# Will this change to a Trainium2 kernel pass its check?

The kernel runs 3 model parts in a row (glmedge, zamba, falcon3) on the 8 cores of one Trainium2 chip. It is written with Tile and Bass and kept as a source tree under src/, which a build step joins into one file. The check builds it, runs it in the instruction-level simulator with the race detector on, and compares the outputs with a reference. The source before the change passes.

## The change

~~~diff
--- a/src/common/pipeline.py
+++ b/src/common/pipeline.py
@@ -2,12 +2,12 @@
     def __init__(self, k):
         self.k, self.nc, self.turn = k, k.nc, 0
         self.filled, self.by_act, self.by_dve = (k.tc.alloc_semaphore(f"pipe_{name}") for name in ("filled", "by_act", "by_dve"))
-    def piece(self, products, used, evacuate=None):
+    def piece(self, products, used, evacuate=None, shared=False):
         self.turn += 1
         done = {}
         with self.k.tc.tile_critical(name=f"pipe_{self.turn}", done=done) as section:
             for bank, stationary, moving, first, last in products:
-                matmul = self.nc.tensor.matmul(bank, stationary, moving, start=first, stop=last)
+                matmul = self.nc.tensor.matmul(bank, stationary, moving, start=first, stop=last, skip_group_check=shared)
             matmul.then_inc(self.filled, 1)
             done[self.filled, 1] = used
             if evacuate:
--- a/src/glmedge/qkv.py
+++ b/src/glmedge/qkv.py
@@ -1,16 +1,22 @@
 from src.common.types import ACT, BF16, F32, KT, P
 from src.glmedge.plan import QK, V
+EACH = 4
 def project(k, g, i):
-    nc = k.nc
+    nc, pipe, factor = k.nc, k.pipe, g.factor[i]
     bank, _ = k.arena.pair("qkv")
-    for n in range(KT):
-        x = k.exchange.operand(i, n)
-        for at, w in ((slice(0, 256), g.wq), (slice(256, 384), g.wk), (slice(384, 512), g.wv)):
-            first, last = n == 0 and at.start == 0, n == KT - 1 and at.stop == 512
-            k.stream.mark = nc.tensor.matmul(bank[:, at], x, w[n], start=first, stop=last, skip_group_check=True).ins.name
-        yield 512
-    g.qk[i] = k.arena.tile(QK, [P, 384], F32, "qk", i)
-    nc.scalar.activation(g.qk[i][:], bank[:, :384], ACT.Copy, scale=g.factor[i][:])
-    g.v[i] = k.arena.tile(V, [P, P], BF16, "v", i)
-    nc.vector.tensor_scalar_mul(g.v[i][:], bank[:, 384:512], g.factor[i][:])
+    qk, v = g.qk[i], g.v[i] = k.arena.tile(QK, [P, 384], F32, "qk", i), k.arena.tile(V, [P, P], BF16, "v", i)
+    parts = ((slice(0, 256), g.wq), (slice(256, 384), g.wk), (slice(384, 512), g.wv))
+    def evacuate():
+        pipe.act(lambda: nc.scalar.activation(qk[:], bank[:, :384], ACT.Copy, scale=factor[:]))
+        pipe.dve(lambda: nc.vector.tensor_scalar_mul(v[:], bank[:, 384:512], factor[:]), after_act=1)
+        return {(pipe.by_act, 1): [qk], (pipe.by_dve, 1): [v, bank, factor]}
+    for first in range(0, KT, EACH):
+        products = [
+            (bank[:, at], k.exchange.operand(i, n), w[n], n == 0 and at.start == 0, n == KT - 1 and at.stop == 512)
+            for n in range(first, first + EACH) for at, w in parts
+        ]
+        used = [k.exchange.b[i], *(t for _, w in parts for t in w.tiles_of(first, first + EACH))]
+        last = first + EACH == KT
+        pipe.piece(products, used if last else [*used, bank], evacuate if last else None, shared=True)
+        yield 512 * EACH
 
--- a/src/glmedge/wo.py
+++ b/src/glmedge/wo.py
@@ -1,18 +1,22 @@
 from src.common.residual import ROUNDED, X1, send_turned
 from src.common.types import ALU, BF16, F32, KT, OWN, P
+EACH = 8
 def attention_out(k, g, i, side=False):
-    nc = k.nc
+    nc, pipe = k.nc, k.pipe
     bank = k.arena.wide("wo") if side else k.arena.pair("wo")[0]
-    for n in range(KT):
-        mixed = k.exchange.a[i][:, n // 2, n % 2 * P : n % 2 * P + P]
-        k.stream.mark = nc.tensor.matmul(bank[:, :OWN], mixed, g.wo[n], start=n == 0, stop=n == KT - 1).ins.name
+    rounded = g.rounded[i] = k.arena.tile(ROUNDED, [P, OWN], BF16, "x1_bf16", i)
+    x1 = g.x1[i] = k.arena.tile(X1, [P, OWN], F32, "x1", i)
+    def evacuate():
+        for out in (rounded, x1):
+            pipe.dve(lambda: nc.vector.tensor_tensor(out[:], bank[:, :OWN], g.x_own[:, i, :], ALU.add))
+        return {(pipe.by_dve, 1): [rounded], (pipe.by_dve, 2): [x1, bank, g.x_own]}
+    for first in range(0, KT, EACH):
+        mixed = lambda n: k.exchange.a[i][:, n // 2, n % 2 * P : n % 2 * P + P]
+        products = [(bank[:, :OWN], mixed(n), g.wo[n], n == 0, n == KT - 1) for n in range(first, first + EACH)]
+        used, last = [k.exchange.a[i], *g.wo.tiles_of(first, first + EACH)], first + EACH == KT
+        pipe.piece(products, used if last else [*used, bank], evacuate if last else None)
         if not side:
-            yield OWN
-    rounded = k.arena.tile(ROUNDED, [P, OWN], BF16, "x1_bf16", i)
-    nc.vector.tensor_tensor(rounded[:], bank[:, :OWN], g.x_own[:, i, :], ALU.add)
-    g.rounded[i] = rounded
-    g.x1[i] = k.arena.tile(X1, [P, OWN], F32, "x1", i)
-    nc.vector.tensor_tensor(g.x1[i][:], bank[:, :OWN], g.x_own[:, i, :], ALU.add)
+            yield OWN * EACH
 def second_norm(k, g, i):
     yield 900
     send_turned(k, i, g.rounded[i], k.vectors.own("g_m"))
--- a/src/zamba/inproj.py
+++ b/src/zamba/inproj.py
@@ -1,8 +1,10 @@
 from src.common.exchange import sums
 from src.common.norms import rstd_of_parts
-from src.common.types import ALU, BF16, F32, KT, P, WIDTH
+from src.common.tables import SILU
+from src.common.types import ACT, ALU, BF16, F32, KT, P, WIDTH
 from src.zamba.config import CHANNELS, EPS, HEADS, TAPS
 from src.zamba.plan import DIAGONAL, FACTOR_ROW, SILU_Z, TILES_U
+EACH = 4
 def factors(k, z, i):
     nc = k.nc
     factor = z.factor[i] = z.stat(i)
@@ -17,39 +19,42 @@
         nc.tensor.matmul(bank[:, :P], k.consts.ones[:], diagonal[:, part, :], start=part == 0, stop=part == 1)
     z.row[i] = k.arena.tile(FACTOR_ROW, [P, P], F32, "factor_row", i)
     nc.scalar.copy(z.row[i][:], bank[:, :P])
-def to_tokens(k, z, i, row, tiles):
-    count = tiles.stop - tiles.start
-    raw = z.u_bank[i][tiles.start // (TILES_U - 1)][:, : count * P].rearrange("p (m f) -> p m f", m=count)
+def to_tokens(k, z, i, bank, tiles):
+    count, pipe = tiles.stop - tiles.start, k.pipe
+    raw = bank[:, : count * P].rearrange("p (m f) -> p m f", m=count)
     out = z.u[:, tiles, TAPS - 1 + i * P : TAPS - 1 + i * P + P]
-    k.nc.vector.tensor_tensor(out, raw, row[:].unsqueeze(1).to_broadcast([P, count, P]), ALU.mult)
+    row = z.row[i][:].unsqueeze(1).to_broadcast([P, count, P])
+    pipe.dve(lambda: k.nc.vector.tensor_tensor(out, raw, row, ALU.mult))
+    return {(pipe.by_dve, 1): [z.u, bank, z.row[i]]}
 def project_steps_and_states(k, z, i):
-    nc = k.nc
     z.u_bank[i] = [k.arena.main(n, f"u{n}") for n in range(2)]
-    bank = z.u_bank[i][1]
+    bank, x = z.u_bank[i][1], lambda n: k.exchange.operand(i, n)
     z.steps[i] = bank[:, P : P + HEADS]
-    for n in range(KT):
-        k.stream.mark = nc.tensor.matmul(z.steps[i], k.exchange.operand(i, n), z.wdt[:, n, :], start=n == 0, stop=n == KT - 1).ins.name
-        yield 50
-    for n in range(KT):
-        k.stream.mark = nc.tensor.matmul(bank[:, :P], z.wbc[:, n, :], k.exchange.operand(i, n), start=n == 0, stop=n == KT - 1).ins.name
-        yield P
-    to_tokens(k, z, i, z.row[i], slice(TILES_U - 1, TILES_U))
+    k.pipe.piece([(z.steps[i], x(n), z.wdt[:, n, :], n == 0, n == KT - 1) for n in range(KT)], [k.exchange.b[i], z.wdt, bank])
+    yield 50 * KT
+    states = [(bank[:, :P], z.wbc[:, n, :], x(n), n == 0, n == KT - 1) for n in range(KT)]
+    k.pipe.piece(states, [k.exchange.b[i], z.wbc], lambda: to_tokens(k, z, i, bank, slice(TILES_U - 1, TILES_U)))
+    yield P * KT
 def project_values(k, z, i, tiles):
     bank = z.u_bank[i][0]
     for m in tiles:
-        for n in range(KT):
-            w = z.wval[n, m * P : m * P + P]
-            to = bank[:, m * P : m * P + P]
-            k.stream.mark = k.nc.tensor.matmul(to, w, k.exchange.operand(i, n), start=n == 0, stop=n == KT - 1).ins.name
-            yield P
-    if m == TILES_U - 2:
-        to_tokens(k, z, i, z.row[i], slice(0, TILES_U - 1))
+        w = lambda n: z.wval[n, m * P : m * P + P]
+        products = [(bank[:, m * P : m * P + P], w(n), k.exchange.operand(i, n), n == 0, n == KT - 1) for n in range(KT)]
+        used, last = [k.exchange.b[i], *z.wval.tiles], m == TILES_U - 2
+        k.pipe.piece(products, used if last else [*used, bank], (lambda: to_tokens(k, z, i, bank, slice(0, TILES_U - 1))) if last else None)
+        yield P * KT
 def project_gate(k, z, i):
-    bank = k.arena.main(2, "z")
-    for n in range(KT):
-        to = bank[:, :CHANNELS]
-        k.stream.mark = k.nc.tensor.matmul(to, k.exchange.operand(i, n), z.wz[n], start=n == 0, stop=n == KT - 1).ins.name
-        yield CHANNELS
-    z.silu_z[i] = k.arena.tile(SILU_Z, [P, CHANNELS], BF16, "silu_z", i)
-    k.tables.silu(z.silu_z[i][:], bank[:, :CHANNELS], scale=z.factor[i][:])
+    bank, factor, pipe = k.arena.main(2, "z"), z.factor[i], k.pipe
+    silu_z = k.arena.tile(SILU_Z, [P, CHANNELS], BF16, "silu_z", i)
+    def evacuate():
+        pipe.act(lambda: k.nc.scalar.activation(silu_z[:], bank[:, :CHANNELS], ACT.Silu, scale=factor[:]))
+        return {(pipe.by_act, 1): [silu_z, bank, factor]}
+    for first in range(0, KT, EACH):
+        products = [(bank[:, :CHANNELS], k.exchange.operand(i, n), z.wz[n], n == 0, n == KT - 1) for n in range(first, first + EACH)]
+        used, last = [k.exchange.b[i], *z.wz.tiles_of(first, first + EACH)], first + EACH == KT
+        if last:
+            k.tables.use(SILU)
+        pipe.piece(products, used if last else [*used, bank], evacuate if last else None)
+        yield CHANNELS * EACH
+    z.silu_z[i] = silu_z
 
--- a/src/zamba/out.py
+++ b/src/zamba/out.py
@@ -15,13 +15,12 @@
     sum_squares(nc, square[:], gated[:].rearrange("p (s c) -> p s c", s=2), partial[:, :2, :OWN])
     nc.vector.tensor_copy(sums(partial[:]), square[:].unsqueeze(1).to_broadcast([P, CORES, 1]))
 def project_out(k, z, i):
-    nc, partial, mix_t = k.nc, z.partial, z.mix_t[i]
+    pipe, partial, mix_t = k.pipe, z.partial, z.mix_t[i]
     for c in range(4):
-        bank, copy = k.arena.main(2 + c % 2, "zout"), (nc.vector.tensor_copy if c % 2 else nc.scalar.copy)
-        for m in range(4):
-            w = z.wo[m, slice(512 * c, 512 * c + 512)]
-            k.stream.mark = nc.tensor.matmul(bank[:], mix_t[:, m, :], w, start=m == 0, stop=m == 3).ins.name
-            yield 512
-        copy(partial[:, 2 * c : 2 * c + 2, :OWN], bank[:].rearrange("p (s c) -> p s c", s=2))
+        bank, out = k.arena.main(2 + c % 2, "zout"), partial[:, 2 * c : 2 * c + 2, :OWN]
+        products = [(bank[:], mix_t[:, m, :], z.wo[m, slice(512 * c, 512 * c + 512)], m == 0, m == 3) for m in range(4)]
+        evacuate = lambda: pipe.copy_out(c % 2, out, bank[:].rearrange("p (s c) -> p s c", s=2), [bank, partial])
+        pipe.piece(products, [mix_t, *z.wo.tiles], evacuate)
+        yield 512 * 4
     k.exchange.scatter(("a", i), k.exchange.a[i][:], partial[:])
 
~~~

## Review

The diff adds a shared argument to piece in src/common/pipeline.py and moves six generators onto it. How does a piece in that file increment and wait on filled, by_act and by_dve?

~~~text
$ cat -n src/common/pipeline.py | sed -n '1,60p'
1	class Pipeline:
2	    def __init__(self, k):
3	        self.k, self.nc, self.turn = k, k.nc, 0
4	        self.filled, self.by_act, self.by_dve = (k.tc.alloc_semaphore(f"pipe_{name}") for name in ("filled", "by_act", "by_dve"))
5	    def piece(self, products, used, evacuate=None):
6	        self.turn += 1
7	        done = {}
8	        with self.k.tc.tile_critical(name=f"pipe_{self.turn}", done=done) as section:
9	            for bank, stationary, moving, first, last in products:
10	                matmul = self.nc.tensor.matmul(bank, stationary, moving, start=first, stop=last)
11	            matmul.then_inc(self.filled, 1)
12	            done[self.filled, 1] = used
13	            if evacuate:
14	                done |= evacuate()
15	        self.k.stream.mark = section.name
16	    def act(self, emit):
17	        self.nc.scalar.wait_ge(self.filled, 1)
18	        emit().then_inc(self.by_act, 1)
19	    def dve(self, emit, after_act=0):
20	        self.nc.vector.wait_ge(self.filled, 1)
21	        if after_act:
22	            self.nc.vector.wait_ge(self.by_act, after_act)
23	        emit().then_inc(self.by_dve, 1)
24	    def copy_out(self, on_dve, out, bank, finished):
25	        (self.dve if on_dve else self.act)(lambda: (self.nc.vector.tensor_copy if on_dve else self.nc.scalar.copy)(out, bank))
26	        return {(self.by_dve if on_dve else self.by_act, 1): finished}
~~~

The printed lines show that each evacuation waits for filled at 1 and that the tiles in used hang on the entry (filled, 1) of done. They do not show what the critical section tells the scheduler. The diff now takes bank tiles from arena.main, arena.pair and arena.wide before the section. Where does src/common/arena.py place these tiles and when does it release them?

~~~text
$ cat -n src/common/arena.py | sed -n '1,75p'
1	from typing import NamedTuple
2	from concourse.bass import MemoryType
3	from src.common.types import BF16, F32, P
4	REGIONS = {
5	    "gate_up": 49152,
6	    "down": 24576,
7	    "qkv": 16384,
8	    "wo": 8192,
9	    "zin": 37120,
10	    "ring_a": 3 * 4128,
11	    "ring_b": 3 * 4128,
12	    "small_x": 1024,
13	    "const": 4288,
14	    "resid": 6784,
15	    "partial": 2 * 4128,
16	    "temp_a": 9216,
17	    "temp_b": 23072,
18	}
19	BANK = 2048
20	class Place(NamedTuple):
21	    region: str
22	    offset: int
23	    size: int = 0
24	    copies: int = 1
25	    def at(self, i):
26	        return START[self.region] + self.offset + (i % self.copies) * self.size
27	def starts():
28	    at, out = 0, {}
29	    for name, size in REGIONS.items():
30	        assert size % 32 == 0, name
31	        out[name] = at
32	        at += size
33	    return out
34	START = starts()
35	class Arena:
36	    MAIN, SIDE, SINGLE = (0, 2), (4,), (6, 7)
37	    def __init__(self, tc, stack):
38	        self.sbuf = stack.enter_context(tc.sbuf_pool(name="arena", bufs=1))
39	        self.psum = stack.enter_context(tc.psum_pool(name="banks", bufs=1))
40	        self.turn = {self.MAIN: 0, self.SIDE: 0, self.SINGLE: 0}
41	    def tile(self, place, shape, dtype, name, i=0):
42	        width = 4 if dtype == F32 else 2
43	        for n in shape[1:]:
44	            width *= n
45	        end = place.offset + (place.size * place.copies if place.size else width)
46	        assert end <= REGIONS[place.region] and (not place.size or width <= place.size), (name, end, width)
47	        return self.sbuf.tile(list(shape), dtype, name=f"{name}_{i}", offset=place.at(i))
48	    def _banks(self, name, slots, size, dtype):
49	        self.turn[slots] += 1
50	        at = slots[(self.turn[slots] - 1) % len(slots)] * BANK
51	        return self.psum.tile([P, size // (4 if dtype == F32 else 2)], dtype, name=name, offset=at)
52	    def pair(self, name):
53	        self.turn[self.MAIN] += 1
54	        at = self.MAIN[(self.turn[self.MAIN] - 1) % len(self.MAIN)]
55	        return [self.psum.tile([P, 512], F32, name=f"{name}_{n}", offset=(at + n) * BANK) for n in range(2)]
56	    def main(self, n, name):
57	        return self.psum.tile([P, 512], F32, name=name, offset=n * BANK)
58	    def wide(self, name):
59	        return self._banks(name, self.SIDE, 2 * BANK, F32)
60	    def single(self, name, dtype=F32):
61	        return self._banks(name, self.SINGLE, BANK, dtype)
~~~

The lines of src/common/pipeline.py do not say what done means to tile_critical, which the diff's sections all rely on. Which files and lines of the library define tile_critical and its handling of done?

~~~text
$ grep -rnE 'tile_critical|done\b.*(critical|semaphore|wait)' lib/concourse
(library or docs, not printed)
~~~

Arena.tile and main place a tile at an offset given by their arguments, and pair takes banks 0 and 1 or 2 and 3 in turn; the lines show no release rule. The grep pointed to the signature at line 849 of lib/concourse/tile_rust.pyi. What does that text say of done?

~~~text
$ cat -n lib/concourse/tile_rust.pyi | sed -n '847,926p'
(library or docs, not printed)
~~~

The diff moves the allocations at QK, V, X1, ROUNDED and SILU_Z ahead of the first yield, and Arena.tile turns each Place into an address by i modulo copies. Which offsets, sizes and copies do these and the other places of src/ have?

~~~text
$ grep -rnE 'Place\(|^from src.*plan import' src
src/schedule.py:4:from src.falcon3.plan import Falcon3
src/schedule.py:6:from src.glmedge.plan import Glmedge
src/schedule.py:8:from src.zamba.plan import Zamba
src/common/arena.py:20:class Place(NamedTuple):
src/common/stream.py:42:            at = Place(place.region, place.offset + first * columns * 2)
src/common/consts.py:4:AT = {name: Place("const", 256 * i) for i, name in enumerate(("ident", "upto", "after", "ones", "hide"))}
src/common/consts.py:5:EPSILONS = Place("const", 256 * len(AT))
src/common/vectors.py:4:RAW, TURNED, ROW, SPREAD = Place("const", 1344), Place("const", 1600), Place("const", 1728), Place("const", 2304)
src/common/vectors.py:5:PAIRS_RAW, PAIRS = Place("const", 4160), Place("const", 4192)
src/common/exchange.py:4:RING_A, RING_B = Place("ring_a", 0, 4128, 3), Place("ring_b", 0, 4128, 3)
src/common/exchange.py:5:SMALL = Place("small_x", 0)
src/common/residual.py:6:X1, ROUNDED, X2, X3 = Place("resid", 0, 1024, TILES), Place("resid", 3072, 512, TILES), Place("resid", 3072), Place("resid", 0)
src/common/residual.py:7:SENT, JUNK = Place("resid", 4608, 544, TILES), Place("resid", 6240)
src/common/residual.py:8:PARTIAL, TOTAL = Place("partial", 0, 4128, 2), Place("temp_a", 8192)
src/zamba/mix.py:4:from src.zamba.plan import DECAYED, GATED, INTER, TILES_U, VAL_DT
src/zamba/link.py:3:from src.zamba.plan import CROSS
src/zamba/inproj.py:5:from src.zamba.plan import DIAGONAL, FACTOR_ROW, SILU_Z, TILES_U
src/zamba/decay.py:3:from src.zamba.plan import DECAYS, FADE, STEPS
src/zamba/plan.py:6:WZ, WVAL, WBC, WDT, WO = Place("zin", 0), Place("zin", 16384), Place("zin", 32768), Place("zin", 36864), Place("qkv", 0)
src/zamba/plan.py:7:SKIP, FACTORS = Place("const", 3936), Place("const", 4064, 32, TILES)
src/zamba/plan.py:8:U, INTER, TAPS_D, SKIP_D = (Place("temp_b", at) for at in (0, 3872, 14592, 19712))
src/zamba/plan.py:9:VAL_T, GATED = Place("temp_b", 4896), Place("temp_b", 4896)
src/zamba/plan.py:10:PUT, GET = Place("temp_b", 5920, 256, TILES), Place("temp_b", 6688)
src/zamba/plan.py:11:VAL_DT, MIX_T, DECAYED = Place("temp_b", 6944), Place("temp_b", 6944), Place("temp_b", 7968, 1024, 2)
src/zamba/plan.py:12:STEPS, FADE, CROSS = Place("temp_b", 10016), Place("temp_b", 10016), Place("temp_b", 12064)
src/zamba/plan.py:13:FACTOR_ROW, DIAGONAL, DECAYS = Place("temp_b", 12832, 512, 2), Place("temp_b", 13856), Place("temp_b", 14368)
src/zamba/plan.py:14:SILU_Z, SMALL, STATS = Place("temp_b", 20736, 1024, 2), Place("temp_b", 22784, 32, 5), Place("temp_b", 14464, 32, 4)
src/zamba/conv.py:3:from src.zamba.plan import GET, PUT, TILES_U, VAL_T
src/zamba/out.py:6:from src.zamba.plan import MIX_T
src/glmedge/mlp.py:8:from src.glmedge.plan import FACTORS, HID, HID_T, SILU
src/glmedge/rope.py:4:from src.glmedge.plan import BY_COS, BY_SIN, Q_T, TURNED_QK
src/glmedge/plan.py:6:WQ, WK, WV = Place("qkv", 0), Place("qkv", 8192), Place("qkv", 12288)
src/glmedge/plan.py:7:WO, GATE, UP, DOWN = Place("wo", 0), Place("gate_up", 0), Place("gate_up", 24576), Place("down", 0)
src/glmedge/plan.py:8:X, X_OWN = Place("down", 0, 4096, TILES), Place("zin", 32768)
src/glmedge/plan.py:9:COS, SIN, GAIN, GAIN_RAW = (Place("const", at) for at in (3456, 3648, 3840, 3904))
src/glmedge/plan.py:10:STATS, FACTORS = Place("temp_b", 14080, 32, 16), Place("const", 4064, 32, TILES)
src/glmedge/plan.py:11:QK, TURNED_QK, BY_COS, BY_SIN = (Place("temp_b", at) for at in (0, 1536, 2304, 3072))
src/glmedge/plan.py:12:V, K_T, Q_T = Place("temp_b", 3840, 256, TILES), Place("temp_b", 4608), Place("temp_b", 5376, 512, 2)
src/glmedge/plan.py:13:PROBS, PROBS_T, MIXED = Place("temp_b", 6400, 1536, 2), Place("temp_b", 9472, 1536, 2), Place("temp_b", 12544, 512, TILES)
src/glmedge/plan.py:14:SILU, HID, HID_T = Place("temp_a", 0, 768, 2), Place("temp_a", 1536, 768, 4), Place("temp_a", 4608, 1536, 2)
(60 lines in all)
~~~

The diff's generators hold banks and tiles across yields, and arena.pair and single take their banks in turn, while main goes by its argument and wide starts at bank 4. Where in src/ is each bank taken, where are the changed generators queued, and where are qk and silu_z read?

~~~text
$ grep -rnE 'arena\.(pair|main|wide|single)|project\(|attention_out|project_(gate|values|steps|out)|g\.(qk|v|x1|rounded)\[|silu_z|\.steps\[|tiles_of|pipe\.' src
src/schedule.py:21:        loom.weave(qkv.project(k, g, i), norm, *attend)
src/schedule.py:31:    loom.weave(wo.attention_out(k, g, 0))
src/schedule.py:36:    loom.weave(wo.attention_out(k, g, 1), attend[2])
src/schedule.py:41:        yield from wo.attention_out(k, g, 2, side=True)
src/schedule.py:67:            loom.weave(inproj.project_steps_and_states(k, z, 0), turned, *sides)
src/schedule.py:68:            loom.weave(inproj.project_values(k, z, 0, (0, 1)), turned, *sides)
src/schedule.py:105:            loom.weave(inproj.project_steps_and_states(k, z, i), before, *rest)
src/schedule.py:108:            loom.weave(inproj.project_values(k, z, i, (0, 1)), before, first, *rest)
src/schedule.py:111:            loom.weave(out.project_out(k, z, i - 1), first, *rest)
src/schedule.py:116:        loom.weave(inproj.project_values(k, z, i, (2, 3)), first, *rest)
src/schedule.py:119:        loom.weave(inproj.project_gate(k, z, i), first, before, *rest)
src/schedule.py:122:    loom.weave(out.project_out(k, z, 2), *ends)
src/common/stream.py:57:    def tiles_of(self, first, last):
src/common/vectors.py:37:        bank = k.arena.single("vectors_t", BF16)[:].rearrange("p (n f) -> p n f", n=8)
src/common/vectors.py:41:        bank = k.arena.single("spread")
src/common/residual.py:11:        bank = k.arena.single("parts")
src/common/residual.py:24:    bank = k.arena.single("turned", BF16)[:].rearrange("p (n f) -> p n f", n=8)
src/zamba/mix.py:9:    bank = k.arena.single("val", BF16)
src/zamba/mix.py:16:    both = k.arena.wide("mix")
src/zamba/mix.py:30:        nc.vector.tensor_tensor(gated[:], inter[:], z.silu_z[i][:], ALU.mult)
src/zamba/mix.py:32:        nc.vector.tensor_tensor(gated[:], own, z.silu_z[i][:], ALU.mult)
src/zamba/link.py:6:    bank = k.arena.single("cross")[:].rearrange("p (j f) -> p j f", j=4)
src/zamba/chain.py:24:    while i not in z.silu_z or i not in z.cross:
src/zamba/inproj.py:15:    bank = k.arena.single("factor_row")
src/zamba/inproj.py:25:def project_steps_and_states(k, z, i):
src/zamba/inproj.py:27:    z.u_bank[i] = [k.arena.main(n, f"u{n}") for n in range(2)]
src/zamba/inproj.py:29:    z.steps[i] = bank[:, P : P + HEADS]
src/zamba/inproj.py:31:        k.stream.mark = nc.tensor.matmul(z.steps[i], k.exchange.operand(i, n), z.wdt[:, n, :], start=n == 0, stop=n == KT - 1).ins.name
src/zamba/inproj.py:37:def project_values(k, z, i, tiles):
src/zamba/inproj.py:47:def project_gate(k, z, i):
src/zamba/inproj.py:48:    bank = k.arena.main(2, "z")
src/zamba/inproj.py:53:    z.silu_z[i] = k.arena.tile(SILU_Z, [P, CHANNELS], BF16, "silu_z", i)
src/zamba/inproj.py:54:    k.tables.silu(z.silu_z[i][:], bank[:, :CHANNELS], scale=z.factor[i][:])
src/zamba/decay.py:7:    nc.vector.scalar_tensor_tensor(x[:], z.steps[i], z.factor[i][:], z.bias, ALU.mult, ALU.add)
src/zamba/decay.py:22:    bank = k.arena.wide("exponents")
src/zamba/decay.py:26:    sums = k.arena.single("sums")
src/zamba/plan.py:19:        self.put, self.get, self.decayed, self.factor, self.silu_z, self.dt, self.log = {}, {}, {}, {}, {}, {}, {}
src/zamba/conv.py:5:    bank = k.arena.single("conv")
src/zamba/out.py:10:    bank = k.arena.single("mix_t", BF16)[:].rearrange("p (n f) -> p n f", n=8)
src/zamba/out.py:17:def project_out(k, z, i):
(88 lines in all)
~~~

The stub gave only the type of done. The list of places showed QK at temp_b 0 with one copy, SILU_Z and PROBS with two, ROUNDED and X1 with one per token tile. Which page of the docs speaks of done, entry waits and tile release in a critical section?

~~~text
$ grep -rnE 'done=|tile_critical|released? (a|the|its) (tile|slot)|offset=' docs
(library or docs, not printed)
~~~

The grep listed places in src/schedule.py from line 21 to line 122 that weave the changed generators with others. Who reads qk of another token tile while a changed generator already holds its newly allocated output?

~~~text
$ cat -n src/schedule.py | sed -n '10,89p'
10	def loads(k, g, z, f):
11	    g.load_first()
12	    g.load_rest()
13	    for layer in (g, z, f):
14	        layer.load_vectors()
15	def attention_part(k, g):
16	    loom, due = k.loom, k.exchange.due
17	    loom.weave(prologue.first_norm(k, g, 0))
18	    attend = []
19	    for i in range(3):
20	        norm = Side(prologue.first_norm(k, g, i + 1) if i < 2 else iter(()))
21	        loom.weave(qkv.project(k, g, i), norm, *attend)
22	        drain(norm)
23	        if i == 0:
24	            g.load_own()
25	            k.vectors.load()
26	        attend.append(Side(attention.attend(k, g, i)))
27	    loom.until(lambda: attend[1].done, *attend[:2])
28	    loom.reach(due["a", 0])
29	    k.vectors.turn()
30	    k.stream.release(4)
31	    loom.weave(wo.attention_out(k, g, 0))
32	    norm = Side(wo.second_norm(k, g, 0))
33	    loom.until(lambda: norm.done, norm, attend[2])
34	    k.stream.release(4)
35	    loom.reach(due["a", 1], attend[2])
36	    loom.weave(wo.attention_out(k, g, 1), attend[2])
37	    norm = Side(wo.second_norm(k, g, 1))
38	    loom.until(lambda: norm.done and attend[2].done, norm, attend[2])
39	    def last_tile():
40	        yield k.exchange.left(("a", 2)) + 5000
41	        yield from wo.attention_out(k, g, 2, side=True)
42	        yield from wo.second_norm(k, g, 2)
43	    return Side(last_tile())
44	def mlp_part(k, g, z, f, last):
45	    loom = k.loom
46	    first, second = Side(mlp.factor(k, g, 0)), Side(mlp.factor(k, g, 1))
47	    loom.until(lambda: first.done, first, last)
48	    k.stream.need("gate and up")
49	    loom.stream.wait = 0
50	    loom.weave(mlp.gate_up(k, g, 0, (0, 1)), second, last)
51	    k.read_rank()
52	    z.load_weights()
53	    loom.until(lambda: last.done and second.done, second, last)
54	    z.make_constants()
55	    f.make_constants()
56	    sides, keys_0 = [], Side(keys.turn_keys(k, f, 0), 8000)
57	    for i in range(3):
58	        turned = Side(mlp.turn_hidden(k, g, i), 3000)
59	        if i < 2:
60	            loom.until(lambda: i + 1 in g.factor_m, *sides)
61	            loom.weave(mlp.gate_up(k, g, i + 1, (0,)), turned, keys_0, *sides)
62	        else:
63	            drain(keys_0)
64	            z.start()
65	            loom.until(lambda: 0 in z.row, *sides)
66	            k.stream.need("values")
67	            loom.weave(inproj.project_steps_and_states(k, z, 0), turned, *sides)
68	            loom.weave(inproj.project_values(k, z, 0, (0, 1)), turned, *sides)
69	        loom.until(lambda: turned.done, turned, *sides)
70	        k.stream.need("down")
71	        k.stream.rate = 190.0
72	        loom.weave(mlp.down(k, g, i), *sides)
73	        sides.append(Side(finished(k, g, z, i)))
74	        if i == 0:
75	            factor = Side(mlp.factor(k, g, 2))
76	            sides.append(factor)
77	        if i < 2:
78	            loom.weave(mlp.gate_up(k, g, i + 1, (1,)), keys_0, *sides)
79	    return sides
80	def finished(k, g, z, i):
81	    end = glmedge_finish.finish(k, g, i)
82	    while i not in g.x2:
83	        yield next(end)
84	    after = next(end, 0)
85	    yield k.exchange.left(("b", i)) + (4000, 9000, 5000)[i]
86	    yield from inproj.factors(k, z, i)
87	    if after:
88	        yield 1000
89	        yield from end
~~~

Lines 19 to 26 weave project(i) with the attend generator of earlier token tiles while QK has a single copy, so its old reader matters. The doc grep pointed to docs/trainium-docs/programming-models/02-tile.md, lines 48 to 65 and 118 to 160. What makes an old tile lose its bytes, allocation or first write?

~~~text
$ cat -n docs/trainium-docs/programming-models/02-tile.md | sed -n '46,66p'
(library or docs, not printed)
~~~

Lines 16 to 43 and 66 to 68 of src/schedule.py hand sides to loom.weave, and the changed qkv yields 2048 at a time in place of 512. Where do the yields of attend fall, and does src/glmedge define loom.weave or Tables?

~~~text
$ grep -rnE 'def (weave|attend|rope|turn|use|silu|tiles_of|reach|until|step|__next__|operand)|yield|\.qk\b|SILU|g\.factor|budget|weave' src/glmedge
src/glmedge/prologue.py:9:        yield 2200
src/glmedge/prologue.py:22:        yield 8 * P
src/glmedge/prologue.py:26:    total = g.factor[i] = g.stat(i)
src/glmedge/mlp.py:4:from src.common.tables import SILU as SILU_SET
src/glmedge/mlp.py:8:from src.glmedge.plan import FACTORS, HID, HID_T, SILU
src/glmedge/mlp.py:12:    yield k.exchange.left(("b", i)) + (0, 0, 6000)[i]
src/glmedge/mlp.py:13:    g.factor_m[i] = g.stat(i, place=FACTORS)
src/glmedge/mlp.py:14:    rstd_of_parts(k, g.factor_m[i][:], sums(k.exchange.b[i][:]), WIDTH, EPS)
src/glmedge/mlp.py:16:    nc, pipe, factor = k.nc, k.pipe, g.factor_m[i]
src/glmedge/mlp.py:18:    silu = {half: k.arena.tile(SILU, [P, HALF], BF16, "silu", half) for half in halves}
src/glmedge/mlp.py:38:            k.tables.use(SILU_SET)
src/glmedge/mlp.py:40:        yield 2 * HALF * len(halves) * EACH
src/glmedge/mlp.py:41:def turn_hidden(k, g, i):
src/glmedge/mlp.py:48:        yield 500
src/glmedge/mlp.py:58:        yield 512 * BLOCKS
src/glmedge/rope.py:7:    heads = g.qk[i][:].rearrange("p (h e) -> p h e", h=3)
src/glmedge/plan.py:14:SILU, HID, HID_T = Place("temp_a", 0, 768, 2), Place("temp_a", 1536, 768, 4), Place("temp_a", 4608, 1536, 2)
src/glmedge/plan.py:28:        self.v, self.x1, self.factor, self.factor_m, self.qk, self.hid, self.hid_t = {}, {}, {}, {}, {}, {}, {}
src/glmedge/finish.py:4:    yield k.exchange.left(("a", i)) + (2000, 8000, 4000)[i]
src/glmedge/finish.py:6:    yield 4500 if i == 1 else 0
src/glmedge/finish.py:11:    yield (1500, 5000, 2500)[i]
src/glmedge/finish.py:14:        yield k.exchange.left(("b", i)) + 3000
src/glmedge/attention.py:17:def attend(k, g, i):
src/glmedge/attention.py:20:    yield 1500
src/glmedge/attention.py:22:    yield 500
src/glmedge/attention.py:24:    yield 2200
src/glmedge/attention.py:29:    yield 500
src/glmedge/wo.py:10:            yield OWN
src/glmedge/wo.py:17:    yield 900
src/glmedge/qkv.py:11:        yield 512
src/glmedge/qkv.py:12:    g.qk[i] = k.arena.tile(QK, [P, 384], F32, "qk", i)
src/glmedge/qkv.py:13:    nc.scalar.activation(g.qk[i][:], bank[:, :384], ACT.Copy, scale=g.factor[i][:])
src/glmedge/qkv.py:15:    nc.vector.tensor_scalar_mul(g.v[i][:], bank[:, 384:512], g.factor[i][:])
~~~

Line 48 of the Tile page answers the release question for tiles placed with offset=: the first write to such a tile is held until earlier-written tiles on the same bytes have been used for the last time. The grep under src/glmedge showed the yields of attend but not weave or Tables. The second piece of project_steps_and_states now reads z.row[i] before its yield of P * KT. For later token tiles, what do lines 90 to 122 of src/schedule.py emit before each changed generator starts?

~~~text
$ cat -n src/schedule.py | sed -n '90,124p'
90	def zamba_part(k, g, z, f, sides):
91	    loom = k.loom
92	    turned = Side(keys.turn_keys(k, f, 1))
93	    ends, before = [turned], None
94	    def first_output():
95	        yield from zamba_finish.finish(k, z, 0, g.x2[0])
96	        yield 3000
97	        while not turned.done:
98	            yield 500
99	        falcon3_rope.spread_zero(k, f)
100	        yield from falcon3_chain.decode(k, f, z.x3[0])
101	    for i in range(3):
102	        rest = sides + ends
103	        if i:
104	            loom.until(lambda: i in z.row, *rest)
105	            loom.weave(inproj.project_steps_and_states(k, z, i), before, *rest)
106	        first = Side(chain.decays_and_links(k, z, i))
107	        if i:
108	            loom.weave(inproj.project_values(k, z, i, (0, 1)), before, first, *rest)
109	            loom.until(lambda: before.done, before, first, *rest)
110	            k.stream.need("out")
111	            loom.weave(out.project_out(k, z, i - 1), first, *rest)
112	            if i == 2:
113	                k.root.store()
114	            ends.append(Side(first_output() if i == 1 else zamba_finish.finish(k, z, i - 1, g.x2[i - 1])))
115	            rest = sides + ends
116	        loom.weave(inproj.project_values(k, z, i, (2, 3)), first, *rest)
117	        before = Side(chain.values_and_mix(k, z, i))
118	        k.stream.need("gate")
119	        loom.weave(inproj.project_gate(k, z, i), first, before, *rest)
120	        loom.until(lambda: first.done, first, before, *rest)
121	    loom.until(lambda: before.done, before, *ends)
122	    loom.weave(out.project_out(k, z, 2), *ends)
123	    k.root.store()
124	    ends.append(Side(zamba_finish.finish(k, z, 2, g.x2[2])))
~~~

Line 104 settles z.row[i]: the row is set before project_steps_and_states for each i above 0, and line 65 does so for 0. Still open are QK's reader against the coarser yields, Tables.use, tiles_of and the source of operand. On which side of attend's yields stands rope, how does weave advance a side, and what do those definitions return?

~~~text
$ grep -rnE 'rope\.|rotate|def (weave|use|silu|tiles_of|operand|until|step|advance|__getitem__)|return self\.b|return \[?self\.tiles|self\.tiles|ACT\.Silu|tables\.(use|silu)|next\(|\.at \+?=|\.(now|left|credit|debt|owed|wait) [-+]?=|in self\.loaded|for side in' src
src/schedule.py:49:    loom.stream.wait = 0
src/schedule.py:83:        yield next(end)
src/schedule.py:84:    after = next(end, 0)
src/schedule.py:99:        falcon3_rope.spread_zero(k, f)
src/schedule.py:125:    loom.until(lambda: all(side.done for side in sides + ends), *sides, *ends)
src/common/stream.py:22:    def _next(self):
src/common/stream.py:30:            yield self._next() / self.rate if self.queue else 500
src/common/stream.py:33:            self._next()
src/common/stream.py:36:            self._next()
src/common/stream.py:40:        self.k, self.each, self.order, self.tiles = k, each, order, []
src/common/stream.py:43:            self.tiles.append(k.arena.tile(at, [P, each, columns], BF16, f"{name}_{first}"))
src/common/stream.py:48:        for i, tile in enumerate(self.tiles):
src/common/stream.py:54:    def __getitem__(self, at):
src/common/stream.py:56:        return self.tiles[n // self.each][:, n % self.each, columns]
src/common/stream.py:57:    def tiles_of(self, first, last):
src/common/stream.py:58:        return self.tiles[first // self.each : -(-last // self.each)]
src/common/tables.py:6:    def use(self, name):
src/common/tables.py:16:    def silu(self, out, in_, **how):
src/common/tables.py:18:        self.nc.scalar.activation(out, in_, ACT.Silu, **how)
src/common/weave.py:6:        self.wait -= ns
src/common/weave.py:8:            wait = next(self.steps, None)
src/common/weave.py:9:            self.done, self.wait = wait is None, wait or 0
src/common/weave.py:15:    for side in sides:
src/common/weave.py:22:        for side in sides:
src/common/weave.py:24:    def weave(self, main, *sides):
src/common/weave.py:29:    def until(self, ready, *sides):
src/common/vectors.py:46:    def __getitem__(self, name):
src/common/exchange.py:38:    def operand(self, i, n):
src/common/exchange.py:39:        return self.b[i][:, n // 2, n % 2 * P : n % 2 * P + P]
src/zamba/inproj.py:54:    k.tables.silu(z.silu_z[i][:], bank[:, :CHANNELS], scale=z.factor[i][:])
src/zamba/decay.py:11:def step_sizes(k, z, i):
src/zamba/conv.py:14:    k.tables.silu(z.put[i][:], bank[:STATE, :P])
src/zamba/conv.py:15:    k.tables.silu(z.get[i][:], bank[STATE:, :P])
src/zamba/conv.py:19:    k.tables.silu(z.val_t[i][:].rearrange("p m f -> p (m f)"), bank[:])
src/glmedge/mlp.py:24:            pipe.act(lambda: nc.scalar.activation(silu[half][:], gate[:, :HALF], ACT.Silu, scale=factor[:]))
src/glmedge/mlp.py:38:            k.tables.use(SILU_SET)
src/glmedge/rope.py:5:def rotate(k, g, i):
src/glmedge/attention.py:6:from src.glmedge.rope import rotate, to_dimensions
src/glmedge/attention.py:19:    turned = rotate(k, g, i)
src/falcon3/chain.py:6:from src.falcon3.rope import rotate, to_dimensions
(43 lines in all)
~~~

The grep put rotate at src/glmedge/attention.py line 19, before attend's first yield at line 20; Side takes its next step once its wait is used up (src/common/weave.py lines 6 to 9). Operand reads b[i], tiles_of rounds outward, and silu issues the same ACT.Silu. How the critical section's entry waits work was not read and stays open. The question for the check is whether these sections keep order and results.

## Verdict

1. The change puts six generators into Pipeline.piece sections. Inside a section, pipe.act and pipe.dve wait for filled (pipeline lines 17 and 20).
2. Bank overlap: arena lines 52 to 57 reuse banks 0 to 3. Middle pieces hand the bank over at filled 1, last ones after evacuation. In qkv, DVE waits for by_act 1 (pipeline line 22), so by_dve 1 covers both bank readers. In wo, the bank hangs on by_dve 2.
3. QK has one copy at temp_b 0. By line 48 of the Tile page, the first write to the new tile is held until the last use of the one written earlier on its bytes. That write comes after three yields of 2048, while rotate of the earlier token tile stands before attend's first yield of 1500 (attention lines 19, 20). The old reader is likely emitted first; the body of weave was not read.
4. z.row[i] is read sooner, but schedule lines 65 and 104 wait for it. silu_z[i] is still published after the last yield, so chain line 24 waits as before.
5. Operand reads exchange.b[i] (exchange line 39), which used lists; tiles_of (stream line 58) covers the weights. skip_group_check stays for the shared qkv bank. tables.silu issues the same ACT.Silu (tables line 18).
6. Open: the section's entry waits and count handling, lines 118 to 160 of the Tile page, were not read. mlp lines 24 and 38 use pipe.act and tables.use alike, which proves nothing. This weighs most, and it likely comes out clean.

Forecast: passes.

## The check

~~~text
tile_stack_glmedge_zamba_falcon3.py: 48 modules, 1583 lines
Relative error of output 0 in the simulator: 4.297e-03
Relative error of output 1 in the simulator: 6.472e-03
Relative error of output 2 in the simulator: 7.220e-03
1 passed
~~~

## What the pass rests on

The check passed, with relative errors from 4.297e-03 to 7.220e-03. It does not show why, and the entry waits and the counts of done stayed open. The earlier grep pointed to docs/trainium-docs/programming-models/02-tile.md, lines 118 to 160. Does Tile order the engines of one section among themselves, or does that rest on the wait for filled at src/common/pipeline.py?

~~~text
$ cat -n docs/trainium-docs/programming-models/02-tile.md | sed -n '116,166p'
(library or docs, not printed)
~~~

Line 118 says that Tile puts no waits between the instructions of a section's body. For a section with done=, line 153 says that Tile holds each instruction in the body until prior work on the tensors which that instruction accesses is finished, and that code after the section which depends on what the body did with a listed tile is held until the tile's value is reached. By line 157, a wait_ge written in the body on a listed semaphore is raised by the count which that semaphore had when the section began. The order of ACT after the last matmul of a piece therefore rests on line 17 of src/common/pipeline.py. What does the check report when that wait alone is gone?

Pipeline.act waits until filled has counted the last matmul of its own section before ACT reads the bank. The changed qkv, project_gate and project_out evacuations depend on it, because Tile puts no wait between the instructions of a section's body. Without the wait, ACT is held by work before the section, such as the previous pieces, but not by the matmuls of the same piece. The activation of qk should then read bank columns 0 to 383 while PE still writes them, with no order between the two accesses.

~~~diff
--- a/src/common/pipeline.py
+++ b/src/common/pipeline.py
@@ -14,7 +14,6 @@
                 done |= evacuate()
         self.k.stream.mark = section.name
     def act(self, emit):
-        self.nc.scalar.wait_ge(self.filled, 1)
         emit().then_inc(self.by_act, 1)
     def dve(self, emit, after_act=0):
         self.nc.vector.wait_ge(self.filled, 1)
~~~

The build should succeed, and the simulated run should stop on a conflict between a PE matmul write and an ACT read of a PSUM bank, likely the qkv bank of the first token tile.

~~~text
tile_stack_glmedge_zamba_falcon3.py: 48 modules, 1582 lines
E   concourse.bass_interp.WorkerRaceCondition: Worker process crashed during simulation: 1 (exit code 1), 2 (exit code 1), 3 (exit code 1), 4 (exit code 1), 5 (exit code 1), 6 (exit code 1), 7 (exit code 1), 8 (exit code 1)
E   Worker 1 raised bass_rust.PsumBankConflict: PSUM bank conflict (core 0): Activation READ(qkv_0_299) and the earlier PE WRITE(qkv_0_299) both use PSUM bank 0, partitions 0-31, and nothing orders them: the earlier instruction is PE instruction #96 and engine Activation is only synchronized with PE instructions through #68. Two engines may not access one 2048-byte PSUM bank within the same 32-partition quadrant at the same time, reads included and whether or not their bytes overlap (here partitions 0-127 on PE and 0-127 on Activation): the bank is one single-ported RAM per partition and the hardware does not arbitrate. On trn2 the NEFF runs to completion and NRT reports TRAINIUM_NC_ERROR_TYPE_PSUM_COLLISION (NRT_EXEC_COMPLETED_WITH_ERR, code 1004), a colliding read can return corrupted data and a colliding Activation or DVE write is mostly dropped; measured for every pairing of a PE write, an Activation read or write and a DVE read or write in one block, clean across quadrants and across banks. Order the two with a semaphore wait, or put them on different banks. (neuron-cc's schedul
E   Prior Instruction I-376 :  PE Matmult out=[dt.float32@qkv_0_299_set+384:[[512, 128], [1, 128]]] in=[dt.bfloat16@wv_8_0_144_set+896:[[1024, 128], [1, 128]], dt.bfloat16@ring_b_0_122_set+1934:[[2064, 128], [1, 128]]] start_tensor_calc=False stop_tensor_calc=True tile_size=(128, 128) tile_position=(0, 0)  update:S[pipe_filled]++1 layer=timed_kernel
E   Current Instruction I-377 : ACT Activation wait:S[pipe_filled]>=3 out=[dt.float32@qk_0_301_set:[[384, 128], [1, 384]]] in=[dt.float32@qkv_0_299_set:[[512, 128], [1, 384]], 0, dt.float32@stat_0_292_set:[[1, 128], [1, 1]], 0] func=ActivationFunctionType.Copy  update:S[pipe_by_act]++1 layer=timed_kernel
E   Prior WRITE AP: PhysicalAccessPattern(ap=[[512, 128], [1, 128]], offset=384, dtype=dt.float32, dynamic_ap_info=None, memref='qkv_0_299', memsetref='qkv_0_299_set', shape_register=None, bass_ap=None)
E   Current READ AP: PhysicalAccessPattern(ap=[[512, 128], [1, 384]], offset=0, dtype=dt.float32, dynamic_ap_info=None, memref='qkv_0_299', memsetref='qkv_0_299_set', shape_register=None, bass_ap=None)
E   Prior Instruction Traceback:
E     File "test_sim_stack_glmedge_zamba_falcon3.py", line 1161, in test_tile_stack_glmedge_zamba_falcon3
E       _rtest()
E     File "test_sim_stack_glmedge_zamba_falcon3.py", line 867, in test_tile_stack_glmedge_zamba_falcon3
E       _ret = tile_stack_glmedge_zamba_falcon3_kernel(tc, ins, outs)
E     File "src/main.py:18, in tile_stack_glmedge_zamba_falcon3_kernel
E       schedule__run(common_kernel__Kernel(tc, ins, outs, stack))
E     File "src/schedule.py:130, in schedule__run
E       sides = schedule__mlp_part(k, g, z, f, schedule__attention_part(k, g))
E     File "src/schedule.py:21, in schedule__attention_part
E       loom.weave(glmedge_qkv__project(k, g, i), norm, *attend)
E     File "src/common/weave.py:25, in weave
E       for columns in main:
E     File "src/glmedge/qkv.py:20, in glmedge_qkv__project
E       pipe.piece(products, used if last else [*used, bank], evacuate if last else None, shared=True)
E     File "src/common/pipeline.py:10, in piece
E       matmul = self.nc.tensor.matmul(bank, stationary, moving, start=first, stop=last, skip_group_check=shared)
E   Current Instruction Traceback:
E     File "test_sim_stack_glmedge_zamba_falcon3.py", line 1161, in test_tile_stack_glmedge_zamba_falcon3
E       _rtest()
E     File "test_sim_stack_glmedge_zamba_falcon3.py", line 867, in test_tile_stack_glmedge_zamba_falcon3
E       _ret = tile_stack_glmedge_zamba_falcon3_kernel(tc, ins, outs)
E     File "src/main.py:18, in tile_stack_glmedge_zamba_falcon3_kernel
E       schedule__run(common_kernel__Kernel(tc, ins, outs, stack))
E     File "src/schedule.py:130, in schedule__run
E       sides = schedule__mlp_part(k, g, z, f, schedule__attention_part(k, g))
E     File "src/schedule.py:21, in schedule__attention_part
E       loom.weave(glmedge_qkv__project(k, g, i), norm, *attend)
E     File "src/common/weave.py:25, in weave
E       for columns in main:
E     File "src/glmedge/qkv.py:20, in glmedge_qkv__project
E       pipe.piece(products, used if last else [*used, bank], evacuate if last else None, shared=True)
E     File "src/common/pipeline.py:14, in piece
E       done |= evacuate()
...
E       emit().then_inc(self.by_act, 1)
E     File "src/glmedge/qkv.py:10, in <lambda>
E       pipe.act(lambda: nc.scalar.activation(qk[:], bank[:, :384], common_types__ACT.Copy, scale=factor[:]))
E   (The other workers' errors are in this exception's `raised`, and on stderr.)
1 failed
~~~

## Why

In the last piece of src/glmedge/qkv.py, the wait for pipe_filled in Pipeline.act (src/common/pipeline.py) holds ACT's read of the qkv bank until that piece's last matmul has counted. By docs/trainium-docs/programming-models/02-tile.md, Tile adds no waits between the instructions of a tile_critical body. The changed kernel passed with this wait. With the line removed, the printed qk activation waited for pipe_filled >= 3, ACT was synchronized with PE only through #68, and its read of bank 0 raised PsumBankConflict against the write of PE #96. The runs do not isolate the DVE waits, the bank handover through done, or the QK placement.

In these runs, ACT's read of the qkv bank held when ordered after its projection's last matmul, and failed when ordered only after earlier ones.

Read before the verdict: src/common/pipeline.py:1-60, src/common/arena.py:1-75, lib/concourse/tile_rust.pyi:847-926, src/schedule.py:10-89, docs/trainium-docs/programming-models/02-tile.md:46-66, src/schedule.py:90-124.
